# Will this change to a Trainium2 kernel pass its check?

The kernel runs 3 model parts in a row (persimmon, moonl, qwen317) on the 8 cores of one Trainium2 chip. It is written with Tile and Bass and kept as a source tree under src/, which a build step joins into one file. The check builds it, runs it in the instruction-level simulator with the race detector on, and compares the outputs with a reference. The source before the change passes.

## The change

~~~diff
--- a/src/moonl/down.py
+++ b/src/moonl/down.py
@@ -32,7 +32,7 @@
 def run(ctx, plan, squares, normed, send):
     plan.arrived = {i: ctx.tile("m_arrived", [P, c.WIDTH], BF) for i in ORDER}
     plan.y = ctx.tile("m_y1", [c.MY_TOKENS, c.WIDTH], BF)
-    pipe, ring, sums = Pipeline(ctx, "m_down"), Banks(ctx, "m_down", range(6)), Banks(ctx, "m_sum", [6, 7])
+    pipe, ring, sums = Pipeline(ctx, "m_down"), Banks(ctx, "m_down", range(6)), Banks(ctx, "m_sum", [6])
     def scatter(ex, i, part):
         ex.scatter(plan.arrived[i][:], part[:], "R (S j) f -> S (R j) f", j=OWN)
     first, *rest = ORDER
--- a/src/schedule.py
+++ b/src/schedule.py
@@ -82,11 +82,12 @@
     exchange.publish(ctx, 0, plan.y0[:], p.TILES, plan.hg_arrived)
     ctx.stage()
     ctx.const.log_and_exp(ctx)
-    sums = m_down.run(ctx, plan, lambda a: take.squares(ctx, after, plan.y, a), lambda: take.normed(ctx, after, plan.y),
-                      lambda: take.send(ctx, after))
+    def normed():
+        take.normed(ctx, after, plan.y)
+        for quarter in (2, 3):
+            q_loads.turn_keys(ctx, after, quarter, keys[quarter], Banks(ctx, "kT", [7]))
+    sums = m_down.run(ctx, plan, lambda a: take.squares(ctx, after, plan.y, a), normed, lambda: take.send(ctx, after))
     ctx.stage()
-    for quarter in (2, 3):
-        q_loads.turn_keys(ctx, after, quarter, keys[quarter], ring)
     return sums
 def qwen(ctx, before, plan, sums):
     with ctx.tc.manual_schedule(engines=ENGINES):
~~~

## Review

The change cuts the bank list of m_sum from 6 and 7 to 6 and moves the two turn_keys calls of quarters 2 and 3 into the normed callback on bank 7. How does src/moonl/down.py use its two bank rings, m_down and m_sum, and when does it call squares, normed and send?

~~~text
$ cat -n src/moonl/down.py | sed -n '1,80p'
1	from src.common.arena import Banks
2	from src.common.exchange import Exchange
3	from src.common.pipeline import Pipeline
4	from src.common.types import ALU, BF, ENGINES, F32, OWN, P
5	from src.moonl import config as c
6	ORDER = (4, 0, 1, 2, 3)
7	def tile(ctx, plan, i, pipe, ring):
8	    nc, part, banks = ctx.nc, ctx.tile("m_part", [P, c.WIDTH], BF), [ring.next([P, 512], F32) for _ in range(c.WIDTH // 512)]
9	    with pipe.section() as s:
10	        for a, y in enumerate(banks):
11	            cols = slice(512 * a, 512 * a + 512)
12	            for k in range(c.HT):
13	                last = nc.tensor.matmul(y[:], plan.hid[:, k, i].rearrange("p r j -> p (r j)"), plan.w_down[:, k, cols],
14	                                        start=k == 0, stop=k == c.HT - 1)
15	            engine = ("act", "dve")[(a + i) % 2]
16	            s.wait(engine, "full", s.add("full", last))
17	            s.add(engine, nc.scalar.mul(part[:, cols], y[:], 0.5) if engine == "act" else nc.vector.tensor_scalar_mul(part[:, cols], y[:], 0.5))
18	        s.finish([plan.hid, plan.w_down], "full")
19	        s.finish([part, *banks], "act", "dve")
20	    return part
21	def collect(ctx, plan, tiles, ring, chunks=range(c.WIDTH // 512), done=None):
22	    n = c.MY_TOKENS
23	    lo, hi = OWN * min(tiles), OWN * (max(tiles) + 1)
24	    for a in (512 * k for k in chunks):
25	        y = ring.next([n, 512], F32)
26	        for t, i in enumerate(tiles):
27	            ctx.nc.tensor.matmul(y[:], ctx.const.pick_i[:, i, :n], plan.arrived[i][:, a : a + 512], start=t == 0,
28	                                 stop=t == len(tiles) - 1)
29	        ctx.nc.vector.tensor_tensor(plan.y[lo:hi, a : a + 512], y[lo:hi, :], plan.x3[lo:hi, a : a + 512], ALU.add)
30	        if done:
31	            done(a // 512)
32	def run(ctx, plan, squares, normed, send):
33	    plan.arrived = {i: ctx.tile("m_arrived", [P, c.WIDTH], BF) for i in ORDER}
34	    plan.y = ctx.tile("m_y1", [c.MY_TOKENS, c.WIDTH], BF)
35	    pipe, ring, sums = Pipeline(ctx, "m_down"), Banks(ctx, "m_down", range(6)), Banks(ctx, "m_sum", [6, 7])
36	    def scatter(ex, i, part):
37	        ex.scatter(plan.arrived[i][:], part[:], "R (S j) f -> S (R j) f", j=OWN)
38	    first, *rest = ORDER
39	    with ctx.tc.manual_schedule(engines=ENGINES):
40	        with Exchange(ctx, [plan.arrived[first][:]], "m_first") as ex:
41	            scatter(ex, first, tile(ctx, plan, first, pipe, ring))
42	        parts = [tile(ctx, plan, rest[0], pipe, ring)]
43	        collect(ctx, plan, [first], sums, done=squares)
44	        normed()
45	        parts.append(tile(ctx, plan, rest[1], pipe, ring))
46	        send()
47	        with Exchange(ctx, [plan.arrived[i][:] for i in rest], "m_down") as ex:
48	            for n, i in enumerate(rest):
49	                scatter(ex, i, parts[n] if n < 2 else tile(ctx, plan, i, pipe, ring))
50	    return [lambda k=k: collect(ctx, plan, rest, sums, (k,)) for k in range(c.WIDTH // 512)]
~~~

Which rings and stages stand ahead of the m_down.run call in src/schedule.py?

~~~text
$ cat -n src/schedule.py | sed -n '1,80p'
1	from src.common import exchange, warm
2	from src.common.arena import Banks
3	from src.common.types import ENGINES
4	from src.moonl import attention as m_attention
5	from src.moonl import config as m
6	from src.moonl import down as m_down
7	from src.moonl import latent
8	from src.moonl import loads as m_loads
9	from src.moonl import oproj as m_oproj
10	from src.moonl import query
11	from src.moonl import up as m_up
12	from src.moonl.plan import Plan as Moonl
13	from src.persimmon import attention, down, heads, ln1, ln2, loads, oproj, up
14	from src.persimmon import config as p
15	from src.persimmon.plan import Plan as Persimmon
16	from src.qwen317 import attention as q_attention
17	from src.qwen317 import heads as q_heads
18	from src.qwen317 import loads as q_loads
19	from src.qwen317 import out, take
20	from src.qwen317.plan import Plan as Qwen
21	def persimmon(ctx, plan, after):
22	    loads.x(ctx, plan, (0,))
23	    loads.qkv(ctx, plan)
24	    loads.mine(ctx, plan)
25	    loads.x(ctx, plan, (1,))
26	    ctx.const.first(ctx)
27	    heads.load_tables(ctx, plan, slice(0, 1))
28	    loads.biases(ctx, plan)
29	    attention.run(ctx, plan, oproj.begin(ctx, plan))
30	    loads.up(ctx, plan)
31	    loads.down(ctx, plan)
32	    ctx.stage()
33	    ctx.const.blocks(ctx)
34	    oproj.run(ctx, plan)
35	    ln2.run(ctx, plan)
36	    ctx.stream.hold(plan.hg_arrived)
37	    m_loads.q(ctx, after)
38	    up.run(ctx, plan)
39	    m_loads.lift(ctx, after)
40	    ctx.stage()
41	    m_loads.tables(ctx, after)
42	    q_loads.masks(ctx, later := Qwen())
43	    q_loads.tables(ctx, later)
44	    finish = down.run(ctx, plan, lambda a: moonl_begins(ctx, plan, after, a), lambda a: load_ahead(ctx, plan, after, a))
45	    ctx.stage()
46	    return finish, later
47	def load_ahead(ctx, before, plan, a):
48	    if a:
49	        ctx.stream.hold(before.sent[a])
50	        m_loads.o(ctx, plan, a - 1)
51	    if a == 1:
52	        m_loads.turn_lift(ctx, plan)
53	def moonl_begins(ctx, before, plan, a):
54	    plan.y0 = before.y
55	    if a < latent.CHUNKS:
56	        latent.squares(ctx, plan, a)
57	    if a == latent.CHUNKS - 1:
58	        latent.norm(ctx, plan)
59	def moonl(ctx, plan, after, finish_before):
60	    latent.turn_own(ctx, plan)
61	    latent.project(ctx, plan)
62	    query.run(ctx, plan)
63	    finish_before()
64	    ctx.stream.hold(plan.lat_arrived)
65	    keys = [q_loads.keys(ctx, quarter) for quarter in range(4)]
66	    m_loads.mlp(ctx, plan)
67	    q_loads.weights(ctx, after)
68	    latent.turn_all(ctx, plan)
69	    m_attention.run(ctx, plan)
70	    m_attention.lift(ctx, plan)
71	    ctx.stage()
72	    m_oproj.run(ctx, plan)
73	    ctx.stage()
74	    ring = Banks(ctx, "kT", [2, 3])
75	    for quarter in (0, 1):
76	        q_loads.turn_keys(ctx, after, quarter, keys[quarter], ring)
77	    ctx.stage()
78	    q_loads.gain(ctx, after)
79	    ctx.stream.hold(plan.hg_arrived)
80	    q_loads.values(ctx, after)
~~~

The first lines showed that down.run calls squares inside collect, then normed, then send, all in a manual schedule, and that the returned sums use the same m_sum ring later. In schedule.py the quarters 0 and 1 run outside that block. What follows line 80, and in which order does qwen call its parts?

~~~text
$ cat -n src/schedule.py | sed -n '74,140p'
74	    ring = Banks(ctx, "kT", [2, 3])
75	    for quarter in (0, 1):
76	        q_loads.turn_keys(ctx, after, quarter, keys[quarter], ring)
77	    ctx.stage()
78	    q_loads.gain(ctx, after)
79	    ctx.stream.hold(plan.hg_arrived)
80	    q_loads.values(ctx, after)
81	    m_up.run(ctx, plan)
82	    exchange.publish(ctx, 0, plan.y0[:], p.TILES, plan.hg_arrived)
83	    ctx.stage()
84	    ctx.const.log_and_exp(ctx)
85	    sums = m_down.run(ctx, plan, lambda a: take.squares(ctx, after, plan.y, a), lambda: take.normed(ctx, after, plan.y),
86	                      lambda: take.send(ctx, after))
87	    ctx.stage()
88	    for quarter in (2, 3):
89	        q_loads.turn_keys(ctx, after, quarter, keys[quarter], ring)
90	    return sums
91	def qwen(ctx, before, plan, sums):
92	    with ctx.tc.manual_schedule(engines=ENGINES):
93	        out.begin(ctx, plan, before.y)
94	        take.copies(ctx, plan)
95	        ps = q_heads.project(ctx, plan)
96	        sums[0]()
97	        q_heads.norm_and_turn(ctx, plan, ps)
98	        sums[1]()
99	        s = q_attention.scores(ctx, plan)
100	        sums[2]()
101	        q_attention.softmax(ctx, plan, s)
102	        q_attention.mix(ctx, plan)
103	        out.send(ctx, plan)
104	        warm.pe(ctx, 14, plan.w_o[:, 0, :512])
105	        out.store(ctx, plan)
106	    exchange.publish(ctx, 1, before.y[:], m.TILES, plan.arrived)
107	def run(ctx):
108	    first, second = Persimmon(), Moonl()
109	    finish, third = persimmon(ctx, first, second)
110	    sums = moonl(ctx, second, third, finish)
111	    qwen(ctx, second, third, sums)
~~~

The schedule lines leave open what turn_keys issues. Which tiles and stream requests does src/qwen317/loads.py use in keys and turn_keys?

~~~text
$ cat -n src/qwen317/loads.py | sed -n '1,80p'
1	import concourse.bass as bass
2	from src.common import evac
3	from src.common.arena import Banks
4	from src.common.stream import small
5	from src.common.types import ALU, BF, F32, OWN, P
6	from src.qwen317 import config as c
7	def weights(ctx, plan):
8	    plan.w_qkv = ctx.tile("q_w_qkv", [P, c.KT, 512], BF)
9	    plan.w_o = ctx.tile("q_w_o", [P, c.HEADS_A_KEY, c.WIDTH], BF)
10	    ctx.stream.load(plan.w_qkv, *((plan.w_qkv[:, :, lo:hi], ctx.ins[f"qwen317_w_{name}"].rearrange("(p k) c -> p k c", p=P))
11	                                  for name, lo, hi in (("q", 0, 256), ("k", 256, 384), ("v", 384, 512))))
12	    ctx.stream.rows(plan.w_o, ctx.ins["qwen317_w_o"], order="(k p) c -> p k c")
13	def cache(ctx, name):
14	    return ctx.ins[f"qwen317_{name}_past"].rearrange("b h (p s) e -> p b (h s) e", s=c.ST)
15	def values(ctx, plan):
16	    plan.v_past = ctx.tile("v_past", [P, c.BATCH, c.ST, c.HEAD], BF)
17	    ctx.stream.load(plan.v_past, *((plan.v_past[:, b : b + 8], cache(ctx, "v")[:, b : b + 8]) for b in (0, 8)))
18	def keys(ctx, quarter):
19	    k_past = ctx.tile("k_past", [P, 4, c.ST, c.HEAD], BF)
20	    ctx.stream.load(k_past, (k_past[:], cache(ctx, "k")[:, 4 * quarter : 4 * quarter + 4]))
21	    return k_past
22	def turn_keys(ctx, plan, quarter, k_past, ring):
23	    if quarter == 0:
24	        plan.kT = [ctx.tile("q_kT", [P, 8, c.PAST], BF) for _ in range(2)]
25	    for b in range(0, 4, 2):
26	        ps = ring.next([P, 2, c.PAST], BF)
27	        for a in range(2):
28	            for s in range(c.ST):
29	                ctx.nc.tensor.transpose(ps[:, a, 128 * s : 128 * s + 128], k_past[:, b + a, s, :], ctx.const.ident[:])
30	        at = 4 * (quarter % 2) + b
31	        evac.copy(ctx, plan.kT[quarter // 2][:, at : at + 2, :], ps[:])
32	def masks(ctx, plan):
33	    g = ctx.nc.gpsimd
34	    plan.of_batch, plan.source = ctx.tile("of_batch", [P, c.BATCH, c.PAIR], BF), ctx.tile("source", [P, c.PAIR], BF)
35	    plan.own_row, plan.head = ctx.tile("own_row", [P, c.PAIR], BF), ctx.tile("head", [P, 2], F32)
36	    def where(tile, pattern, base, row, op=ALU.is_equal, fill=0.0):
37	        g.affine_select(tile, tile, pattern=pattern, compare_op=op, fill=fill, base=base, channel_multiplier=row)
38	    g.memset(plan.of_batch[:], 1.0)
39	    for d in range(c.HEADS_A_KEY):
40	        where(plan.of_batch[:, :, 16 * d : 16 * d + 16], [[1, 16], [-1, 16]], 0, 0)
41	    g.memset(plan.source[:], 0.0)
42	    pid, rows = ctx.nc.sync.partition_id(), slice(OWN * c.SOURCE, OWN * c.SOURCE + OWN)
43	    small(ctx, plan.source[64:80, :OWN], ctx.const.ident[rows, bass.ds(pid * OWN, OWN)], "sync")
44	    g.memset(plan.own_row[:], 0.0)
45	    by_four = plan.own_row[:].rearrange("p (d e f) -> p d e f", d=2, f=4)
46	    for n in range(c.GROUPS):
47	        where(by_four[:, :, :, n], [[-16, 2], [-4, 4]], -33 * n, 1, ALU.not_equal, 1.0)
48	    g.memset(plan.head[:], 0.0)
49	    for n in range(c.ROWS // 16):
50	        block = ctx.tile("head_block", [P, 1], F32)
51	        g.memset(block[:], 1.0)
52	        where(block[:], [[0, 1]], -16 * n, 1, ALU.is_ge)
53	        where(block[:], [[0, 1]], 16 * n + 15, -1, ALU.is_ge)
54	        g.tensor_tensor(plan.head[:, n % 2 : n % 2 + 1], plan.head[:, n % 2 : n % 2 + 1], block[:], ALU.add)
55	def tables(ctx, plan):
56	    nc = ctx.nc
57	    plan.table = ctx.tile("q_table", [c.ROWS, 2, 2, c.HEAD], F32)
58	    raw = ctx.tile("q_raw", [c.ROWS, 4, c.HEAD], BF)
59	    for n, name in enumerate(("cos", "sin")):
60	        for half in range(2):
61	            small(ctx, raw[:, n, 64 * half : 64 * half + 64], ctx.ins[f"qwen317_{name}"].broadcast_to([c.ROWS, 64]), "gpsimd")
62	    for n, name in enumerate(("g_qn", "g_kn")):
63	        small(ctx, raw[:, 2 + n, :], ctx.ins[f"qwen317_{name}"].unsqueeze(0).broadcast_to([c.ROWS, c.HEAD]), "gpsimd")
64	    for n, factor in enumerate((c.SCALE, 1.0)):
65	        nc.vector.scalar_tensor_tensor(plan.table[:, n, 0, :], raw[:, 0, :], factor, raw[:, 2 + n, :], ALU.mult, ALU.mult)
66	        for half in range(2):
67	            lo, other = 64 * half, 64 - 64 * half
68	            nc.vector.scalar_tensor_tensor(plan.table[:, n, 1, lo : lo + 64], raw[:, 1, lo : lo + 64], factor * (2 * half - 1),
69	                                           raw[:, 2 + n, other : other + 64], ALU.mult, ALU.mult)
70	def gain(ctx, plan):
71	    for k in range(c.KT):
72	        ctx.nc.vector.tensor_scalar_mul(plan.w_qkv[:, k, :], plan.w_qkv[:, k, :], ctx.const.col("qwen317_g_a", k))
~~~

How does src/common/arena.py place tiles and banks?

~~~text
$ cat -n src/common/arena.py | sed -n '1,80p'
1	from contextlib import ExitStack
2	from src.common.places import PLACES, SBUF_KB
3	KB = 1024
4	BANK = 2 * KB
5	SIZE = {"bfloat16": 2, "float32": 4}
6	class Arena:
7	    def __init__(self, tc):
8	        self.stack, self.count, self.turns = ExitStack(), 0, {}
9	        self.sb = self.stack.enter_context(tc.sbuf_pool(name="arena", bufs=1))
10	        self.ps = self.stack.enter_context(tc.psum_pool(name="banks", bufs=1))
11	    def _tag(self, name):
12	        self.count += 1
13	        return f"{name}_{self.count}"
14	    def tile(self, name, shape, dtype):
15	        size, *slots = PLACES[name]
16	        turn = self.turns[name] = self.turns.get(name, -1) + 1
17	        offset, need = int(slots[turn % len(slots)] * KB), SIZE[dtype.name]
18	        for n in shape[1:]:
19	            need *= n
20	        assert need <= size * KB and offset + need <= SBUF_KB * KB and offset % 32 == 0, (name, need, size, offset)
21	        return self.sb.tile(shape, dtype, name=name, tag=self._tag(name), offset=offset)
22	    def bank(self, name, shape, dtype, bank):
23	        return self.ps.tile(shape, dtype, name=name, tag=self._tag(name), offset=bank * BANK)
24	    def close(self):
25	        self.stack.close()
26	class Banks:
27	    def __init__(self, ctx, name, banks):
28	        self.mem, self.name, self.banks, self.turn = ctx.mem, name, list(banks), 0
29	    def next(self, shape, dtype):
30	        bank = self.banks[self.turn % len(self.banks)]
31	        self.turn += 1
32	        return self.mem.bank(self.name, shape, dtype, bank)
~~~

The places where banks are placed must be known as a whole. Which lines of src/ build a Banks ring or hold a psum tile?

~~~text
$ grep -rnE 'Banks\(|manual_schedule|psum|PSUM' src
src/qwen317/attention.py:7:    ps = Banks(ctx, "q_qT", [5]).next([P, c.ROWS], BF)
src/qwen317/attention.py:11:    s = Banks(ctx, "q_s", [6]).next([c.ROWS, c.PAST], F32)
src/qwen317/attention.py:33:    ps, pT = Banks(ctx, "q_pT", [7]).next([P, c.ST, c.ROWS], BF), ctx.tile("q_pT", [P, c.ST, c.ROWS], BF)
src/qwen317/attention.py:37:    out = Banks(ctx, "q_mix", [5]).next([P, 2, c.BATCH], F32)
src/qwen317/take.py:21:    spread, ps = plan.n[OWN, :].rearrange("t (p k) -> t k p", k=c.KT), Banks(ctx, "q_hT", [7]).next([P, c.KT, c.BATCH], BF)
src/qwen317/heads.py:6:    ps = Banks(ctx, "q_qkv", [4]).next([c.ROWS, 4, c.HEAD], F32)
src/qwen317/out.py:7:    plan.part_ps, plan.parts = Banks(ctx, "q_o", [3]).next([P, 512], F32), ctx.tile("q_arrived", [P, CORES, 512], BF)
src/qwen317/out.py:23:    y = Banks(ctx, "q_y2", [0]).next([P, 512], F32)
src/moonl/latent.py:22:    turn.with_gain(ctx, Banks(ctx, "m_turn", [6, 7]), plan.n1, lambda k: plan.h[:, k, :], "moonl_g_a")
src/moonl/latent.py:25:    ps = Banks(ctx, "m_kv", [0]).next([n, c.LAT + c.ROT], F32)
src/moonl/latent.py:39:    plan.latT, ring = ctx.tile("m_latT", [P, c.LT + 1, c.TOKENS], BF), Banks(ctx, "m_latT", [6, 7])
src/moonl/down.py:35:    pipe, ring, sums = Pipeline(ctx, "m_down"), Banks(ctx, "m_down", range(6)), Banks(ctx, "m_sum", [6, 7])
src/moonl/down.py:39:    with ctx.tc.manual_schedule(engines=ENGINES):
src/moonl/query.py:7:    plan.qT, ring = ctx.tile("m_qT", [P, c.HEADS, n], BF), Banks(ctx, "m_q", [4, 5])
src/moonl/query.py:16:    rot, ring = ctx.tile("m_rot", [n, c.HEADS, c.ROT], BF), Banks(ctx, "m_rot", [1, 2])
src/moonl/query.py:26:    ps = Banks(ctx, "m_rotT", [3]).next([P, c.PAIRS, n], BF)
src/moonl/query.py:32:    plan.qL, ring = ctx.tile("m_qL", [P, c.LT, c.TILES, 2, c.PAIRS, 16], BF), Banks(ctx, "m_qL", [0, 1, 2, 4, 5])
src/moonl/up.py:9:    ring = Banks(ctx, "m_gu", range(2, 2 + RING))
src/moonl/attention.py:33:    one_bank, two_banks = Banks(ctx, "m_s", [0, 1, 2, 3]), Banks(ctx, "m_s2", [0, 2])
src/moonl/attention.py:34:    ps_t, ps_m, waiting, pTs = Banks(ctx, "m_pT", [4, 5]), Banks(ctx, "m_mix", [6, 7]), [], {}
src/moonl/attention.py:43:    with ctx.tc.manual_schedule(engines={mybir.EngineType.PE}):
src/moonl/attention.py:65:    plan.mixT, ring = ctx.tile("m_mixT", [P, c.HEADS, n], BF), Banks(ctx, "m_lift", [0, 2])
src/moonl/loads.py:41:    plan.w_kT, ring = ctx.tile("m_w_kT", [P, c.HEADS, c.LAT], BF), Banks(ctx, "m_kT", [7, 6])
src/moonl/oproj.py:10:    ring = Banks(ctx, "m_x3", [4, 5, 6])
src/moonl/oproj.py:36:    turn.with_gain(ctx, Banks(ctx, "m_turn3", [0, 1]), rows, lambda k: own[:, k * n : k * n + n], "moonl_g_m", step=2)
src/schedule.py:74:    ring = Banks(ctx, "kT", [2, 3])
src/schedule.py:92:    with ctx.tc.manual_schedule(engines=ENGINES):
src/common/warm.py:5:    ps = Banks(ctx, "warm", [BANK]).next([P, 512], F32)
src/common/arena.py:10:        self.ps = self.stack.enter_context(tc.psum_pool(name="banks", bufs=1))
src/persimmon/down.py:30:    pipe, ring, sums = Pipeline(ctx, "down"), Banks(ctx, "down", range(6)), Banks(ctx, "sum", [6])
src/persimmon/down.py:35:    with Exchange(ctx, [t[:] for t in plan.arrived], "down") as ex, ctx.tc.manual_schedule(engines=ENGINES):
src/persimmon/ln2.py:28:    own, ring = ctx.tile("h2", [P, c.KT * n], BF), Banks(ctx, "turn2", [6, 7])
src/persimmon/up.py:10:    ring = Banks(ctx, "up", range(RING))
src/persimmon/attention.py:33:    ps_qk, ps_v, ps_t, ps_m = (Banks(ctx, name, [bank]) for name, bank in (("qk", 0), ("v", 1), ("turn", 6), ("mix", 7)))
src/persimmon/attention.py:34:    one_bank, two_banks, ps_ln = Banks(ctx, "s", [2, 3, 4]), Banks(ctx, "s2", [2, 4]), Banks(ctx, "ln1", [5])
src/persimmon/attention.py:35:    early, waiting, turned_p, turned, normed = Banks(ctx, "ln1", [2, 3, 4, 5]), [], [], {}, {}
src/persimmon/attention.py:49:    with ctx.tc.manual_schedule(engines={mybir.EngineType.PE}):
src/persimmon/attention.py:62:        qkv.bias_rows(ctx, plan, Banks(ctx, "bias", [6, 7]))
src/persimmon/oproj.py:7:    ring, plan.x1_ps = Banks(ctx, "x1_ps", [0, 1, 2, 3]), []
~~~

In the block the down ring takes banks 0 to 5, the sum ring 6, and q_hT and the moved kT take 7. Tiles are placed at fixed offsets from PLACES. At which offsets do k_past, q_kT, q_n, m_part, q_sq and m_arrived lie?

~~~text
$ cat -n src/common/places.py | sed -n '1,80p'
1	SBUF_KB = 207.5
2	W, A = 16.5, 145.0
3	def _const(byte, size):
4	    return (size / 1024, byte / 1024)
5	CONST = {
6	    "ident": _const(0, 256), "mask": _const(256, 256), "ones": _const(512, 256), "pick": _const(768, 32),
7	    "vec": _const(800, 480), "eps": (32 / 1024, 1280 / 1024, 1312 / 1024), "own16": _const(1344, 32), "own": _const(1376, 192),
8	    "source": _const(9248, 64), "vec_rows": _const(1632, 256), "vec_raw": _const(1888, 256), "pick_i": _const(2848, 1152),
9	    "stats": (160 / 1024, *((2144 + 160 * i) / 1024 for i in range(4))),
10	    "rows": _const(4000, 4096),
11	    "x_own": _const(8096, 4096),
12	    "q_raw": _const(8096, 1024), "own_row": _const(9120, 64), "head": _const(9184, 32), "head_block": _const(9216, 32),
13	    "table": _const(12192, 3072), "swing": _const(15264, 1536),
14	    "m_turn_k": _const(12192, 512), "m_turn_q": _const(12704, 512), "m_cs": _const(13216, 256),
15	    "q_table": _const(13472, 2048), "of_batch": _const(15520, 1024),
16	}
17	PERSIMMON = {
18	    "w_qkv_in": (24, W + 24), "w_qkv": (24, W),
19	    "w_o": (16, *(W + 24 + 16 * a for a in range(4))),
20	    "w_up": (16, *(W + 88.5 + 16 * m for m in range(2))),
21	    "w_down": (8, W, W + 8, W + 16, W + 120.5),
22	    "h": (24, A), "b_qkv": (1.5, A + 59.5), "bias": (1.5, W + 124.5), "moments": (1 / 32, A + 56.5), "first_moments": (1 / 32, A + 56.625, A + 56.6875), "all_moments": (1 / 4, A + 56.75), "x_mine": (4, A + 47), "b_col": (1, A + 57),
23	    "x": (4, *(W + 88.5 + 4 * i for i in range(6))), "n1": (4, *(W + 112.5 + 4 * i for i in range(3))),
24	    "qT": (6, A + 24), "kT": (3, A + 30), "v": (3, A + 33), "sq": (2, A + 36), "qn": (2, A + 38, A + 40), "turned": (1, A + 42, A + 43),
25	    "tmp": (2, A + 44), "p": (1.5, A + 47, A + 48.5, A + 50), "pT": (1.5, A + 51.5, A + 53, A + 54.5),
26	    "one": (1 / 32, *(A + 56 + i / 32 for i in range(16))), "mix_out": (3, A + 56.5), "mix_in": (3, A + 59.5),
27	    "cs": (0.5, A + 46), "gains": (0.5, A + 46.5),
28	    "x1": (8, A + 24), "n2": (4, A + 32), "h2": (3, A + 36), "h2_all": (9, A, A + 3, A + 9, A + 15),
29	    "hid": (12, A + 39), "relu": (1.5, A + 51, A + 52.5, A + 54), "y0": (4, A + 51),
30	    "part": (6, A + 56, A + 32), "arrived": (6, *(A + 6 * a for a in range(4))),
31	}
32	MOONL = {
33	    "m_w_q": (54, W + 24), "m_w_kv": (10.5, W + 78),
34	    "m_w_lift": (18, W + 88.5), "m_w_kT": (9, W + 106.5),
35	    "m_w_o": (12, W, W + 12, A + 39),
36	    "m_w_gu": (24, W + 24), "m_w_down": (12, W + 48),
37	    "m_n1": (3, W + 115.5), "m_h": (2, W + 118.5), "m_lat_own": (1, W + 120.5), "m_lat": (5, A), "m_latT": (5, A + 5),
38	    "m_qT": (2, A + 10), "m_rot": (1.5, A + 12), "m_t1": (3, A + 13.5), "m_t2": (3, W + 121.5), "m_rotT": (1, W + 124.5),
39	    "m_qL": (5.75, A + 32), "m_p": (1.25, A + 56, A + 57.25, A + 58.5), "m_pT": (2, A + 18, A + 20), "m_mixL": (5.75, A + 24),
40	    "m_mixT": (2, A + 30), "m_one": (1 / 32, *(A + 55 + i / 32 for i in range(16))), "m_sq": (1, A + 38),
41	    "m_x3": (6, A + 32), "m_n3": (3, A + 39), "m_h3": (2, A + 42), "m_h3_all": (7.5, W + 88.5, W + 91, W + 96),
42	    "m_hid": (5, A + 44), "m_th": (1.25, A + 10, A + 11.25), "m_gate": (1.25, A + 12.5, A + 13.75),
43	    "m_part": (3, A + 55, A + 58), "m_arrived": (3, A, A + 3, A + 6, A + 16, A + 19), "m_y1": (3, W + 116),
44	}
45	QWEN = {
46	    "k_past": (4, A + 10, W + 106.5, W + 84, W + 110.5), "v_past": (16, W),
47	    "q_kT": (8, W + 16, A + 24), "q_w_qkv": (16, W + 60), "q_w_o": (8, W + 76),
48	    "q_sums": (1 / 32, A + 61), "q_sq": (1, A + 22.5), "q_n": (4, W + 119), "q_hT_own": (0.5, W + 123), "q_hT": (4, W + 24),
49	    "q_h": (4, W + 31), "q_part": (1, W + 35), "q_arrived": (8, W + 36), "q_y2": (1, W + 44), "q_one": (0.125, W + 45),
50	    "q_qk": (1, W + 45.125), "q_u": (1, W + 46.125), "q_t": (1, W + 47.125), "q_sq2": (1, W + 48.125), "q_qkv": (0.75, W + 49.125),
51	    "q_qm": (1, W + 50), "q_p": (1, W + 51), "q_pT": (1, W + 52), "q_dot": (0.5, W + 53), "q_fresh": (0.0625, W + 53.5),
52	    "q_mix": (0.125, W + 53.625),
53	}
54	PLACES = CONST | PERSIMMON | MOONL | QWEN
~~~

The places lines showed q_kT slot 2 at A+24 for 8 KB and k_past slots 3 and 4 at W+84 and W+110.5, clear of the m_down tiles listed there. On the banks, q_s takes 6 and schedule.py line 100 takes a sum between scores and softmax. Which lines of src/qwen317/attention.py write and read q_s?

~~~text
$ cat -n src/qwen317/attention.py | sed -n '1,60p'
1	from src.common import evac
2	from src.common.arena import Banks
3	from src.common.types import ACT, ALU, AX, BF, F32, P
4	from src.qwen317 import config as c
5	def scores(ctx, plan):
6	    nc, one = ctx.nc, plan.one
7	    ps = Banks(ctx, "q_qT", [5]).next([P, c.ROWS], BF)
8	    nc.tensor.transpose(ps[:], plan.qkv[:, 0, :], ctx.const.ident[:])
9	    qm = ctx.tile("q_qm", [P, c.BATCH, c.PAIR], BF)
10	    nc.vector.tensor_tensor(qm[:], ps[:, : c.PAIR].unsqueeze(1).broadcast_to([P, c.BATCH, c.PAIR]), plan.of_batch[:], ALU.mult)
11	    s = Banks(ctx, "q_s", [6]).next([c.ROWS, c.PAST], F32)
12	    for b in range(c.BATCH):
13	        g = b % c.GROUPS
14	        nc.tensor.matmul(s[32 * g : 32 * g + 32, :], qm[:, b, :], plan.kT[b // 8][:, b % 8, :], start=b < c.GROUPS,
15	                         stop=b >= c.BATCH - c.GROUPS)
16	    dot = ctx.tile("q_dot", [c.ROWS, c.HEAD], F32)
17	    nc.vector.tensor_tensor(dot[:], plan.qkv[:, 0, :], plan.qkv[:, 1, :], ALU.mult)
18	    nc.vector.reduce_sum(one[:, 12:13], dot[:], axis=AX.X)
19	    return s
20	def softmax(ctx, plan, s):
21	    nc, one = ctx.nc, plan.one
22	    plan.p, plan.fresh = ctx.tile("q_p", [c.ROWS, c.PAST], BF), ctx.tile("q_fresh", [c.ROWS, c.PAIR], BF)
23	    nc.vector.reduce_max(one[:, 13:14], s[:], axis=AX.X)
24	    nc.vector.tensor_scalar(one[:, 14:15], one[:, 13:14], one[:, 12:13], -1.0, ALU.max, ALU.mult)
25	    nc.scalar.activation(plan.p[:], s[:], ACT.Exp, bias=one[:, 14:15], scale=1.0, accum_out=one[:, 15:16])
26	    nc.scalar.activation(one[:, 16:17], one[:, 12:13], ACT.Exp, bias=one[:, 14:15], scale=1.0)
27	    nc.vector.tensor_tensor(one[:, 17:18], one[:, 15:16], one[:, 16:17], ALU.add)
28	    nc.vector.reciprocal(one[:, 18:19], one[:, 17:18])
29	    nc.vector.tensor_scalar_mul(plan.p[:], plan.p[:], one[:, 18:19])
30	    nc.vector.tensor_scalar(plan.fresh[:], plan.own_row[:], one[:, 16:17], one[:, 18:19], ALU.mult, ALU.mult)
31	def mix(ctx, plan):
32	    nc = ctx.nc
33	    ps, pT = Banks(ctx, "q_pT", [7]).next([P, c.ST, c.ROWS], BF), ctx.tile("q_pT", [P, c.ST, c.ROWS], BF)
34	    for k in range(c.ST):
35	        nc.tensor.transpose(ps[:, k, :], plan.p[:, 128 * k : 128 * k + 128], ctx.const.ident[:])
36	    evac.copy(ctx, pT[:], ps[:])
37	    out = Banks(ctx, "q_mix", [5]).next([P, 2, c.BATCH], F32)
38	    nc.tensor.matmul(out[:].rearrange("p d b -> p (d b)"), plan.qkv[:, 2, :], plan.fresh[:], start=True, stop=False)
39	    by_head = pT[:].rearrange("p k (g d b) -> p k g d b", g=c.GROUPS, d=2)
40	    for b in range(c.BATCH):
41	        for k in range(c.ST):
42	            nc.tensor.matmul(out[:, :, b], plan.v_past[:, b, k, :], by_head[:, k, b % c.GROUPS, :, b], start=False,
43	                             stop=b == c.BATCH - 1 and k == c.ST - 1)
44	    plan.mix = ctx.tile("q_mix", [P, 3 * c.BATCH], BF)
45	    nc.gpsimd.memset(plan.mix[:, c.PAIR :], 0.0)
46	    evac.copy(ctx, plan.mix[:, : c.PAIR], out[:].rearrange("p d b -> p (d b)"))
~~~

q_s is written at attention.py lines 12-15, after sums[1], and read at 23 and 25, after sums[2]. How Tile treats a tile that is given over while a later instruction still reads it is not shown by src/. Which lines of the docs speak of release and of overlapping pool tiles?

~~~text
$ grep -rnE 'released|overlap' docs
(library or docs, not printed)
~~~

The page docs/trainium-docs/programming-models/02-tile.md, line 48, says tiles with offsets may overlap and Tile adds waits. The order of the qwen block and what manual_schedule does with waits decides whether there is a cycle. Which lines of the Tile page name offset placement and manual_schedule?

~~~text
$ grep -rnE 'manual_schedule|offset=|written over|overwrit' docs/trainium-docs/programming-models/02-tile.md
(library or docs, not printed)
~~~

Page 02-tile.md lines 48 and 184 showed that the first write of a tile placed with an offset waits for the last use of tiles written earlier on its bytes, and that listed engines keep the written order inside the region. What are ENGINES, WIDTH, TILES and the warm bank?

~~~text
$ grep -rnE 'ENGINES =|WIDTH\b.*=|WIDTH,|^BANK|PAST\b.*=|RING =|^ *TILES.*=' src
src/qwen317/config.py:1:BATCH, WIDTH, HEAD, PAST, HEADS_A_KEY = 16, 2048, 128, 512, 2
src/qwen317/take.py:15:    norms.inverse_root(ctx, s[OWN, 5:6], s[OWN, 4:5], c.EPS, 1.0 / c.WIDTH, OWN)
src/moonl/down.py:21:def collect(ctx, plan, tiles, ring, chunks=range(c.WIDTH // 512), done=None):
src/moonl/config.py:2:TOKENS, WIDTH, HEADS, NOPE, ROT, LAT, HIDDEN = 640, 1536, 12, 128, 64, 384, 4096
src/moonl/config.py:6:TILES = TOKENS // 128
src/common/warm.py:3:BANK = 7
src/common/arena.py:4:BANK = 2 * KB
src/common/stream.py:3:RING = 10
src/common/types.py:7:ENGINES = {mybir.EngineType.PE, mybir.EngineType.Activation, mybir.EngineType.DVE}
src/persimmon/config.py:2:TOKENS, WIDTH, HEADS, HEAD, HIDDEN = 768, 2048, 32, 64, 8192
src/persimmon/config.py:6:TILES = TOKENS // 128
~~~

What does the section around line 184 of the Tile page say about a written order that contradicts a wait?

~~~text
$ cat -n docs/trainium-docs/programming-models/02-tile.md | sed -n '180,212p'
(library or docs, not printed)
~~~

ENGINES in src/common/types.py line 7 holds PE, Activation and DVE, moonl WIDTH is 1536 and the warm bank is 7. Page 02-tile.md line 206 refuses a written order whose slot is freed only later on the same engine. Does the build stop on q_s and sums[2] in bank 6?

## Verdict

1. The change leaves m_sum only bank 6 and moves turn_keys of quarters 2 and 3 into the manual block of m_down, on bank 7.
2. Moved work: down tiles take banks 0-5 (down.py 35), q_hT (take.py 21) and the kT tiles bank 7, with Tile's waits. q_kT slot 2 lies at A+24 to A+32, k_past at W+84 and W+110.5, both clear of m_arrived, m_part, m_hid, m_y1 and q_n (places.py). The k_past loads are requested at schedule.py 65, long before. Low risk.
3. The weighty risk is bank 6 in qwen. WIDTH 1536 gives three chunks. Before, collect in run took 6, 7, 6, then sums[0], sums[1], sums[2] took 7, 6, 7. Now each takes 6.
4. q_s lies in bank 6 (attention.py 11) and is written by PE at 14. schedule.py 100 then calls sums[2], before softmax at 101 reads q_s on DVE (23) and ACT (25).
5. Tile makes a first write wait for the last use of tiles written earlier on its bytes, so the sums[2] matmul (down.py 27) waits for those reads.
6. The manual order over PE, Activation and DVE (schedule.py 92, types.py 7) puts the DVE add of sums[2] (down.py 29) ahead of reduce_max. The add waits for the matmul, the matmul waits for reduce_max, and reduce_max stands behind the add. This is a cycle, so deadlock.

Forecast: deadlock.

## The check

~~~text
tile_stack_persimmon_moonl_qwen317.py: 44 modules, 1572 lines
E   concourse.bass_interp.DeadlockException: Deadlock detected!
E   Tile m_sum_4238 (needed by I-4239, InstMatmult from src/moonl/down.py:27) is waiting for a slot of tag 'm_sum_558' of pool 'banks' (bufs=1); live tiles on the bytes of that tag's free slots: q_s_4218.
E   If tiles on the same bytes must be live at the same time, give one of them other bytes, for example with offset= or a larger ring window.
Core 0 deadlocked waiting for tile slot m_sum_4238 (space=PSUM, bytes=262144, tag=Some("m_sum_558_banks_98")) in I-4239
(cores stuck: [0]; every core's waits and its program are in check.log)
1 failed
~~~

## Finding the cause

The build stopped as the verdict said: m_sum_4238 waits for bank 6, where q_s_4218 is live. The complete list of rings shows bank 1 with no taker in src/qwen317 or in warm.py. Does q_s in bank 1 remove the cycle and keep bank 7 free for the moved turns?

The message names m_sum_4238, the tile of the matmul at down.py:27, waiting for bytes on which q_s_4218 is live. The change cut the m_sum ring in down.py line 35 from banks 6 and 7 to 6. The first collect takes three tiles, so sums[2] formerly took bank 7 and now takes 6. q_s is placed in bank 6 at attention.py line 11 and written at 14. schedule.py line 100 of the old numbering emits sums[2] before softmax reads q_s at attention.py lines 23 and 25. The matmul needs those reads to be over, reduce_max stands on DVE behind the add of sums[2] (down.py 29), and that add needs the matmul. The manual order forbids any other order, so the scheduler finds a cycle.

~~~diff
--- a/src/qwen317/attention.py
+++ b/src/qwen317/attention.py
@@ -8,7 +8,7 @@
     nc.tensor.transpose(ps[:], plan.qkv[:, 0, :], ctx.const.ident[:])
     qm = ctx.tile("q_qm", [P, c.BATCH, c.PAIR], BF)
     nc.vector.tensor_tensor(qm[:], ps[:, : c.PAIR].unsqueeze(1).broadcast_to([P, c.BATCH, c.PAIR]), plan.of_batch[:], ALU.mult)
-    s = Banks(ctx, "q_s", [6]).next([c.ROWS, c.PAST], F32)
+    s = Banks(ctx, "q_s", [1]).next([c.ROWS, c.PAST], F32)
     for b in range(c.BATCH):
         g = b % c.GROUPS
         nc.tensor.matmul(s[32 * g : 32 * g + 32, :], qm[:, b, :], plan.kT[b // 8][:, b % 8, :], start=b < c.GROUPS,
~~~

The build likely orders everything and the check passes: bank 1 was last taken by the m_down ring, whose tiles are read in the block before qwen, and the three sums share bank 6 with each add ahead of the next matmul in the written order.

~~~text
tile_stack_persimmon_moonl_qwen317.py: 44 modules, 1572 lines
Relative error of output 0 in the simulator: 3.826e-03
Relative error of output 1 in the simulator: 5.262e-03
Relative error of output 2 in the simulator: 5.652e-03
1 passed
~~~

## Why

The change cut the m_sum ring in src/moonl/down.py line 35 from banks 6 and 7 to bank 6, so the tile of sums[2], formerly in bank 7, fell on bank 6, where src/qwen317/attention.py line 11 placed q_s. In the manual schedule of qwen, sums[2] is written between scores and softmax. Its matmul waits for the softmax reads of q_s; reduce_max stands on DVE behind the add of sums[2], and that add waits for the matmul. The build stopped with a deadlock naming m_sum_4238 and the live q_s_4218. With only q_s moved to bank 1, the check passed.

In the source before the change and in the version that passed, sums[2] and q_s lay in different banks; in the failing one they shared bank 6.

Read before the verdict: src/moonl/down.py:1-80, src/schedule.py:1-80, src/schedule.py:74-140, src/qwen317/loads.py:1-80, src/common/arena.py:1-80, src/common/places.py:1-80, src/qwen317/attention.py:1-60, docs/trainium-docs/programming-models/02-tile.md:180-212.
